# Will this change to a Trainium2 kernel pass its check?

The kernel runs 3 model parts in a row (pythia, phi, minicpm) on the 8 cores of one Trainium2 chip. It is written with Tile and Bass and kept as a source tree under src/, which a build step joins into one file. The check builds it, runs it in the instruction-level simulator with the race detector on, and compares the outputs with a reference. The source before the change passes.

## The change

~~~diff
--- a/src/common/exchange.py
+++ b/src/common/exchange.py
@@ -88,6 +88,17 @@
         for flow, pieces in sends:
             flow.pieces += len(pieces(0))
             self.told += len(pieces(0))
+    def probe(self, k, flow, there, here, junk, who=4):
+        self.sources += [here]
+        for arm in arms(self.tc, ENG.Pool):
+            if arm.rank == who:
+                self._send(flow, there[0:1, 0:1], here, arm, 0)
+            elif arm.rank == 0:
+                self.cc.wait_inc(flow.slot, arm.engines(who, 0), acquire=[there])
+        for arm in arms(self.tc, ENG.DVE):
+            if arm.rank == 0:
+                k.dve.tensor_copy(out=junk, in_=there)
+        self.probed = getattr(self, "probed", 0) + 1
     def all_to_root(self, flow, pieces, masks, arrived):
         self.sources += [here for _, here in pieces(0)]
         union = 0
--- a/src/pythia/down.py
+++ b/src/pythia/down.py
@@ -1,5 +1,5 @@
 from src.common import pipeline
-from src.common.base import CORES, OWN, P, PARTS, chunk_columns
+from src.common.base import CORES, F32, OWN, P, PARTS, chunk_columns
 from src.common.exchange import GatheredRows, Rows, hand_on
 from src.common.partials import pull
 from src.common.pe import accumulate
@@ -59,6 +59,8 @@
         done[hands.full, full + len(chunks)] = [k.wo[2], k.wdn[len(DOWN) - 1], k.mixT, k.mixR, *k.hid]
         done[hands.free, len(chunks)].append(part)
 def tell(k, i):
+    if i < 3:
+        k.xch.probe(k, k.xch.flow(), k.probe[i][:], k.part[i % 2][0:1, 0, 4, 0:2].bitcast(F32), k.pjunk[:])
     k.told[i] = k.xch.flow()
     k.xch.tell(k.told[i], k.part[i % 2][:])
 def mine(k, i):
@@ -81,8 +83,8 @@
     return k.rows_of[i].store(k.xch, k.sp, k.out[i * P : (i + 1) * P, :])
 def down(k):
     k.rows_of = [*(Rows(x[:]) for x in k.heir.x), *(GatheredRows(k, k.own, n) for n in range(NT - HANDED))]
-    shared = [mine(k, i) for i in range(NT)] + [rows.whole for rows in k.rows_of]
-    k.xch.open(shared, 3 * NT, own_barrier=True)
+    shared = [mine(k, i) for i in range(NT)] + [rows.whole for rows in k.rows_of] + [t[:] for t in k.probe]
+    k.xch.open(shared, 3 * NT + 3, own_barrier=True)
     project(k, 0)
     bias_sum(k, k.bias[:], k.bias16[:])
     k.told = {}
--- a/src/pythia/plan.py
+++ b/src/pythia/plan.py
@@ -42,6 +42,8 @@
     **{f"part{n}": held([P, CORES, PARTS, OW], "down end") for n in range(2)},
     **{f"mine{i}": held([P, OWN], "down end") for i in range(HANDED)},
     **{f"own{n}": held([P, OWN], "down end") for n in range(NT - HANDED)},
+    **{f"probe{n}": held([1, 1], "down end", F32) for n in range(3)},
+    "pjunk": held([1, 1], "down end", F32),
     "bias16": held([P, 2, OWN], "rest down"),
     "bias": held([P, OWN], "down end", F32),
     "xcols": held([P, NT, OWN], "rest end"),
~~~

## Review

The diff adds a probe in src/common/exchange.py that sends a single element from rank 4 to rank 0. How do the existing methods in that file send, wait and order their accesses, and which slots do they use?

~~~text
$ cat -n src/common/exchange.py | sed -n '1,80p'
1	from contextlib import contextmanager
2	from concourse import bass
3	from src.common.base import ALU, BF16, CORES, D, ENG, GROUPS, P
4	from src.common.order import free_of
5	from src.common.routes import arms
6	class Flow:
7	    def __init__(self, slot):
8	        self.slot = slot
9	        self.broadcast = 0
10	        self.pieces = 0
11	class Exchange:
12	    def __init__(self, tc, arena):
13	        self.tc, self.nc, self.arena, self.cc, self.ranks, self.triggers = tc, tc.nc, arena, None, {}, []
14	    def open(self, shared, flows, counted=1, own_barrier=False, pulled=()):
15	        self.collective = self.tc.collective(
16	            replica_groups=GROUPS, shared_outs=shared, shared_ins=pulled, sems=flows + counted,
17	            alternate_barrier_sems=own_barrier,
18	        )
19	        self.cc = self.collective.__enter__()
20	        self.slots = list(self.cc.sems)
21	        self.spare = [self.slots.pop() for _ in range(counted)]
22	        self.sent = self.spare.pop() if counted else None
23	        self.triggers, self.sources, self.told, self.counted = [], [], 0, 0
24	    def close(self):
25	        assert not self.slots, "flows of the block that nothing uses"
26	        for view in self.sources:
27	            self.arena.check_view(view)
28	        self.collective.__exit__(None, None, None)
29	    @contextmanager
30	    def block(self, shared, flows, **kind):
31	        self.open(shared, flows, **kind)
32	        yield self
33	        self.close()
34	    def flow(self):
35	        return Flow(self.slots.pop(0))
36	    def _broadcast(self, flow, there, here, **word):
37	        flow.broadcast += self.cc.remote_dma_broadcast_einops(
38	            there, here, remote_sem=flow.slot, local_sem=self.sent, **word
39	        )
40	        self.triggers.append(self.cc.last_trigger)
41	        self.sources.append(here)
42	        self.counted += 1
43	    def scatter(self, flow, there, here, word, **sizes):
44	        self._broadcast(flow, there, here, rearrange=word, sizes=sizes)
45	    def gather(self, flow, there, here, word, **sizes):
46	        self._broadcast(flow, there, here, repeat=word, sizes=sizes)
47	    def arrive(self, flow, *buffers, pool=False):
48	        self.cc.wait_inc(flow.slot, flow.broadcast, acquire=list(buffers), block_collective=pool)
49	    def tell(self, flow, here):
50	        flow.broadcast = self.cc.remote_sem_update_broadcast(flow.slot, release_for_reading=[here]).ins.remote_sem_inc()
51	    def hear(self, flow):
52	        self.cc.wait_inc(flow.slot, flow.broadcast, block_collective=True)
53	    def pull(self, flow, there, here, word):
54	        read = self.cc.remote_dma_broadcast_einops(there, here, remote_sem=flow.slot, reduce=word, op=ALU.add)
55	        self.cc.wait_inc(flow.slot, read, acquire_for_writing=[here])
56	    def reader(self, inst):
57	        return free_of(self.tc, inst, self.triggers, "the arrivals cover the data")
58	    def _send(self, flow, there, here, arm, target, counted=True):
59	        self.cc.remote_dma(
60	            there, here, remote_sem=flow.slot, local_sem=self.sent if counted else None, pid=arm.chip[target].pnc,
61	            routing_id=arm.chip[target].rid, dma_engine_mask=arm.mask(arm.rank, target),
62	        )
63	    def swap(self, flow, there, here, shared):
64	        for arm in arms(self.tc, ENG.Pool):
65	            other = arm.rank ^ 1
66	            self._send(flow, there(arm.rank), here(arm.rank), arm, other)
67	            self.cc.wait_inc(flow.slot, arm.engines(other, arm.rank), acquire=[shared])
68	    def give(self, flow, there, here, gives):
69	        for arm in arms(self.tc, ENG.Pool):
70	            other = arm.rank ^ 1
71	            if gives(arm.rank):
72	                self._send(flow, there, here, arm, other, counted=False)
73	            else:
74	                self.cc.wait_inc(flow.slot, arm.engines(other, arm.rank), acquire=[there])
75	    def to_root(self, sends, arrived=(), last=False):
76	        self.sources += [here for _, pieces in sends for _, here in pieces(0)]
77	        for arm in arms(self.tc, ENG.Pool):
78	            for flow, pieces in sends if arm.rank else ():
79	                for there, here in pieces(arm.rank):
80	                    self._send(flow, there, here, arm, 0)
~~~

Lines 6 to 80 showed that _send (lines 58 to 62) names self.sent as its local semaphore when counted, that tell at 50 is a separate broadcast update, and that self.counted rises at line 42. Who waits on the sent semaphore, and with which count of increments?

~~~text
$ cat -n src/common/exchange.py | sed -n '75,150p'
75	    def to_root(self, sends, arrived=(), last=False):
76	        self.sources += [here for _, pieces in sends for _, here in pieces(0)]
77	        for arm in arms(self.tc, ENG.Pool):
78	            for flow, pieces in sends if arm.rank else ():
79	                for there, here in pieces(arm.rank):
80	                    self._send(flow, there, here, arm, 0)
81	            if arm.rank == 0:
82	                for flow, buffers in arrived:
83	                    pieces = flow.pieces + sum(len(to(0)) for of, to in sends if of is flow)
84	                    self.cc.wait_inc(flow.slot, pieces * arm.arrivals(), acquire=buffers)
85	            if last:
86	                told = self.told + sum(len(to(0)) for _, to in sends)
87	                self._settle(told * arm.engines(arm.rank, 0) if arm.rank else 0)
88	        for flow, pieces in sends:
89	            flow.pieces += len(pieces(0))
90	            self.told += len(pieces(0))
91	    def all_to_root(self, flow, pieces, masks, arrived):
92	        self.sources += [here for _, here in pieces(0)]
93	        union = 0
94	        for mask in masks:
95	            union |= mask
96	        for arm in arms(self.tc, ENG.Pool):
97	            root = arm.chip[0]
98	            transfers = [
99	                bass.RemoteDMATransfer(
100	                    dma_engine_mask=mask, srcs=[bass.Src(here)],
101	                    dsts=[bass.Dst(there, rid=root.rid, pnc=root.pnc, write_sem=flow.slot.sem)],
102	                )
103	                for mask, (there, here) in zip(masks, pieces(arm.rank))
104	            ]
105	            self.cc.remote_dma_fused(transfers, local_sem=self.sent)
106	            if arm.rank == 0:
107	                self.cc.wait_inc(flow.slot, CORES * sum(mask.bit_count() for mask in masks), acquire=[arrived])
108	            self._settle((self.told * arm.engines(arm.rank, 0) if arm.rank else 0) + union.bit_count())
109	    def settle_broadcasts(self):
110	        assert not self.told
111	        count = self.counted * self.nc.gpsimd.remote_dma_broadcast_local_sem_inc
112	        self.cc.wait_inc(self.sent, count, acquire_for_writing=self.sources)
113	        self.sent, self.sources, self.counted = self.spare.pop(), [], 0
114	    def _settle(self, told):
115	        count = self.counted * self.nc.gpsimd.remote_dma_broadcast_local_sem_inc + told
116	        self.cc.wait_inc(self.sent, count, acquire_for_writing=self.sources, block_collective=True)
117	    def rank(self, queue):
118	        if queue not in self.ranks:
119	            self.ranks[queue] = queue.partition_id()
120	        return self.ranks[queue]
121	    def store(self, queue, out, here, row=None):
122	        return queue.dma_start(out=out, in_=here, cond=self.rank(queue) == 0, max_dma_last_dim=row)
123	def all_to_all(k, there, here, word, pool=False, **sizes):
124	    flow = k.xch.flow()
125	    k.xch.scatter(flow, there, here, word, **sizes)
126	    k.xch.arrive(flow, there, pool=pool)
127	def all_gather(k, whole, parts, word):
128	    flow = k.xch.flow()
129	    for there, here in parts:
130	        k.xch.gather(flow, there, here, word)
131	    k.xch.arrive(flow, whole)
132	def hand_on(k, flow, x, mine, pool=False):
133	    k.xch.gather(flow, x.rearrange("p (r f) -> p r f", r=CORES), mine, "R p f -> S p R f")
134	    k.xch.arrive(flow, x, pool=pool)
135	class Rows:
136	    def __init__(self, whole):
137	        self.whole = whole
138	        self.slots = whole.rearrange("p (r f) -> p r f", r=CORES)
139	    def store(self, xch, queue, out):
140	        return xch.store(queue, out, self.whole, row=2048)
141	class GatheredRows(Rows):
142	    def __init__(self, k, tiles, n):
143	        super().__init__(k.nc.dram_tensor(f"{k.NAME}_rows{n}", [P, D], BF16)[:, :])
144	        self.tiles, self.n = tiles, n
145	    @property
146	    def mine(self):
147	        return self.tiles[self.n][:]
148	    def pieces(self, a, b):
149	        return lambda rank: [(self.slots[:, rank, a:b], self.mine[:, a:b])]
150	    def keep(self, queue, there=None, here=None):
~~~

The diff also touches src/pythia/down.py. In what order do project, tell, mine and the part tiles run there, and is the source tile of the probe written before and overwritten after it?

~~~text
$ cat -n src/pythia/down.py | sed -n '1,80p'
1	from src.common import pipeline
2	from src.common.base import CORES, OWN, P, PARTS, chunk_columns
3	from src.common.exchange import GatheredRows, Rows, hand_on
4	from src.common.partials import pull
5	from src.common.pe import accumulate
6	from src.common.reduce import bias_sum
7	from src.common.routes import pe_arms
8	from src.pythia.attention import owns_rest
9	from src.pythia.config import DOWN, HANDED, NF, NT, OW, SECTIONS
10	def down_matmuls(k, acc, i, c):
11	    ts = slice(i * P, (i + 1) * P)
12	    columns = lambda rows: chunk_columns(rows, c)
13	    hid = lambda f: (k.hid[f][:, ts], columns(DOWN.of(k.wdn, f)))
14	    accumulate(k, acc, [(k.mixT[:, j, ts], columns(k.wo[j][:])) for j in range(2)], last=False)
15	    accumulate(k, acc, [hid(f) for f in range(NF - 1)], first=False, last=False)
16	    for rank in pe_arms(k.nc):
17	        if owns_rest(rank, i):
18	            accumulate(k, acc, [(k.mixR[:, ts], columns(k.wo[2][:]))], first=False, last=False)
19	    return accumulate(k, acc, [hid(NF - 1)], first=False)
20	def project(k, section):
21	    first, to = SECTIONS[section]
22	    tiles = [k.bank("down", [P, CORES, OW], at=[section, n]) for n in range(2)]
23	    out = []
24	    for n, m in enumerate(range(first, to)):
25	        (i, c), acc = divmod(m, PARTS), tiles[n % 2][:]
26	        part = k.part[i % 2]
27	        products = lambda acc=acc, i=i, c=c: down_matmuls(k, acc, i, c)
28	        finished = [part] if c == PARTS - 1 or m == to - 1 else []
29	        finished += [tiles[n % 2]] if n + 2 >= to - first else []
30	        out.append((products, acc, part[:, :, c, :], finished))
31	    pipeline.run_rounding(k, f"down{section}", out, 2, whole=[*k.wdn, *k.wo, k.mixT, k.mixR, *k.hid])
32	def project_last(k):
33	    first, to = SECTIONS[-1]
34	    bank = lambda n: k.bank("down", [P, CORES, OW], at=[len(SECTIONS) - 1, n])
35	    chunks = [(bank(n), m % PARTS) for n, m in enumerate(range(first, to))]
36	    i, done, full, hands = first // PARTS, {}, 0, k.hands
37	    tokens, part = slice(i * P, (i + 1) * P), k.part[i % 2]
38	    def products(features, weights, start=False, stop=False):
39	        return [k.pe.matmul(acc[:], features, chunk_columns(weights, c), start=start, stop=stop) for acc, c in chunks]
40	    with k.tc.tile_critical(name="down_last", done=done):
41	        steps = [(k.mixT[:, j, tokens], k.wo[j][:]) for j in range(2)]
42	        steps += [(k.hid[f][:, tokens], DOWN.of(k.wdn, f)) for f in range(NF)]
43	        free = {0: k.wo[0], 1: k.wo[1]} | {b + 1: k.wdn[n] for n, (_, b) in enumerate(DOWN.cuts)}
44	        for n, (features, weights) in enumerate(steps[:-1]):
45	            *_, last = products(features, weights, start=n == 0)
46	            if n in free:
47	                last.then_inc(hands.full, 1)
48	                full += 1
49	                done[hands.full, full] = [free[n]]
50	        for rank in pe_arms(k.nc):
51	            if owns_rest(rank, i):
52	                products(k.mixR[:, tokens], k.wo[2][:])
53	        for inst in products(*steps[-1], stop=True):
54	            inst.then_inc(hands.full, 1)
55	        for n, (acc, c) in enumerate(chunks):
56	            k.act.wait_ge(hands.full, full + n + 1)
57	            k.copy("a", part[:, :, c, :], acc[:]).then_inc(hands.free, 1)
58	            done[hands.free, n + 1] = [acc]
59	        done[hands.full, full + len(chunks)] = [k.wo[2], k.wdn[len(DOWN) - 1], k.mixT, k.mixR, *k.hid]
60	        done[hands.free, len(chunks)].append(part)
61	def tell(k, i):
62	    k.told[i] = k.xch.flow()
63	    k.xch.tell(k.told[i], k.part[i % 2][:])
64	def mine(k, i):
65	    return k.mine[i][:] if i < HANDED else k.rows_of[i].mine
66	def sum_tile(k, i):
67	    out, letter = mine(k, i), "v" if i < HANDED else "p"
68	    k.xch.hear(k.told[i])
69	    pull(k, k.xch.flow(), out, k.part[i % 2])
70	    k.add(letter, k.work[:], out, k.bias[:])
71	    k.add(letter, out, k.work[:], k.xcols[:, i])
72	def leave(k, i, **last):
73	    rows, flow = k.rows_of[i], k.xch.flow()
74	    if i < HANDED:
75	        hand_on(k, flow, rows.whole, mine(k, i))
76	        store(k, i)
77	    else:
78	        rows.keep(k.pool)
79	        k.xch.to_root([(flow, rows.pieces(0, OWN))], [(flow, [rows.whole])], **last)
80	def store(k, i):
~~~

The settle wait at exchange.py line 116 counts broadcasts plus told; the probe passes 0 as target and leaves counted at True, so line 60 gives it self.sent as local semaphore, and its source sits in sources. In down.py, sum_tile at 66 hears and pulls a part tile. Open hazards: the probe read against a later part overwrite, arrival against reuse, counts on the slots, Pool order, placement of new tiles. What sequence does the rest of down.py set?

~~~text
$ cat -n src/pythia/down.py | sed -n '80,140p'
80	def store(k, i):
81	    return k.rows_of[i].store(k.xch, k.sp, k.out[i * P : (i + 1) * P, :])
82	def down(k):
83	    k.rows_of = [*(Rows(x[:]) for x in k.heir.x), *(GatheredRows(k, k.own, n) for n in range(NT - HANDED))]
84	    shared = [mine(k, i) for i in range(NT)] + [rows.whole for rows in k.rows_of]
85	    k.xch.open(shared, 3 * NT, own_barrier=True)
86	    project(k, 0)
87	    bias_sum(k, k.bias[:], k.bias16[:])
88	    k.told = {}
89	    tell(k, 0)
90	    sum_tile(k, 0)
91	    leave(k, 0)
92	    tell(k, 1)
93	def second(k):
94	    sum_tile(k, 1)
95	    leave(k, 1)
96	def third(k):
97	    project(k, 1)
98	    tell(k, 2)
99	def fifth(k):
100	    project_last(k)
101	    tell(k, 3)
102	def sixth(k):
103	    sum_tile(k, 2)
104	    leave(k, 2)
105	def end(k):
106	    sum_tile(k, 3)
107	    leave(k, 3, last=True)
108	    k.xch.close()
109	def store_last(k):
110	    for i in (2, 3):
111	        store(k, i)
~~~

The probe puts its send in the Pool arm of rank 4 and its wait in that of rank 0. Which lines of src hold pull, arms, engines and free_of, and what do the values of SECTIONS and PARTS come to?

~~~text
$ grep -rnE 'def pull|def arms|def engines|def arrivals|def free_of|SECTIONS|PARTS =|HANDED =|OW =|NT =|def mask|def held|def check_view' src
src/pythia/down.py:9:from src.pythia.config import DOWN, HANDED, NF, NT, OW, SECTIONS
src/pythia/down.py:21:    first, to = SECTIONS[section]
src/pythia/down.py:33:    first, to = SECTIONS[-1]
src/pythia/down.py:34:    bank = lambda n: k.bank("down", [P, CORES, OW], at=[len(SECTIONS) - 1, n])
src/pythia/config.py:4:NT = T // P
src/pythia/config.py:12:OW = CW // CORES
src/pythia/config.py:23:HANDED = 2
src/pythia/config.py:24:SECTIONS = ((0, 10), (10, 15), (15, NT * PARTS))
src/common/partials.py:3:def pull(k, flow, own, partial):
src/common/base.py:16:PARTS = 5
src/common/arena.py:22:def held(shape, life, dtype=BF16, bufs=1, follows=None):
src/common/arena.py:52:    def check_view(self, view):
src/common/order.py:5:def free_of(tc, inst, others, reason):
src/common/routes.py:7:    def mask(self, source, target):
src/common/routes.py:9:    def engines(self, source, target):
src/common/routes.py:11:    def arrivals(self, target=0):
src/common/routes.py:15:def arms(tc, *engines):
src/common/packing.py:90:def held_at(tiles, step):
src/common/exchange.py:53:    def pull(self, flow, there, here, word):
src/common/softmax.py:3:def mask_and_max(k, out, neg, scores, mask, scale):
src/common/softmax.py:7:def mask_block(k, scores, mask):
src/minicpm/config.py:12:ROW = C + ROT
src/minicpm/config.py:25:GATE_ROW = 2400
src/minicpm/layer.py:37:    def arrivals(self):
~~~

PARTS is 5 (base.py line 16) and the sections cover chunks 0 to 9, then 10 to 14, then the last ones, so part 0 is probed at tiles 0 and 2 and project 1 writes part 0 again. down.py takes three slots per tile, 12 in all, and the diff adds three. The probe sends from rank 4 to rank 0 with the mask of its arm and waits for arm.engines(who, 0). Do mask and engines in src/common/routes.py agree for that pair of ranks?

~~~text
$ cat -n src/common/routes.py | sed -n '1,60p'
1	from concourse import libnrt
2	from src.common.base import CORES, NODE_CORES
3	class Arm:
4	    def __init__(self, logical, address):
5	        self.rank = logical % CORES
6	        self.chip = [address[logical - self.rank + r] for r in range(CORES)]
7	    def mask(self, source, target):
8	        return libnrt.get_dma_mask_from_physical(self.chip[source].phys, self.chip[target].phys)
9	    def engines(self, source, target):
10	        return self.mask(source, target).bit_count()
11	    def arrivals(self, target=0):
12	        return sum(self.engines(r, target) for r in range(CORES) if r != target)
13	def addresses():
14	    return {arm.logical: arm.pa for arm in (libnrt.ArmIdentity(n, n=NODE_CORES) for n in range(NODE_CORES))}
15	def arms(tc, *engines):
16	    address = addresses()
17	    for arm in tc.SwitchCoreId(list(engines), n=NODE_CORES):
18	        yield Arm(arm.logical, address)
19	def pe_arms(nc):
20	    for arm in nc.tensor.switch_core_id(n=NODE_CORES):
21	        yield arm.logical % CORES
~~~

engines in routes.py is the bit count of the mask for the same pair. The probe adds a remote_dma with self.sent as local_sem, and its source joins self.sources. Which lines of lib define remote_dma, wait_inc, remote_sem_update_broadcast and how a source is released?

~~~text
$ grep -rnE 'def (remote_dma|wait_inc|remote_sem_update_broadcast|remote_dma_broadcast_einops|collective|last_trigger|block_collective)|local_sem is None|release_for_reading|acquire_for_writing' lib/concourse
(library or docs, not printed)
~~~

The grep pointed to tile.py lines 629 to 801. What does a wait_inc order for buffers in acquire and acquire_for_writing?

~~~text
$ cat -n lib/concourse/tile.py | sed -n '612,691p'
(library or docs, not printed)
~~~

In exchange.py line 58 the fifth argument is target, so the 0 of the probe is the target and counted stays True. The probe raises self.sent and, per tile.py lines 632 to 648, Tile tracks no completion of its source. What do the docs say about how the detector judges semaphore counts and unordered DMA reads?

~~~text
$ grep -rnE 'semaphore race|SemaphoreRace|[Dd]ata race|race detector|different increments|local_sem' docs
(library or docs, not printed)
~~~

The grep of lib pointed to the signal verb at tile.py 1256: which accesses does a release for reading wait for, a send with a local semaphore included?

~~~text
$ cat -n lib/concourse/tile.py | sed -n '1218,1290p'
(library or docs, not printed)
~~~

The tell names the part in release_for_reading, so what this core wrote to the part before comes ahead of the signal (tile.py 1230 to 1232); whether ring order covers the probe's read is open. self.sent gets E extra increments per probe on rank 4 that the last settle wait does not count. The docs pages on DMA may state the rule for a wait below the number of increments in flight. Which lines under the Trainium docs speak of partial counts and several DMAs on one semaphore?

~~~text
$ grep -rnE 'partial (count|completion)|several DMAs|SemaphoreRace|in flight.*semaphore|semaphore.*in flight|intermediate value|out of order' docs/trainium-docs
(library or docs, not printed)
~~~

The result did not show the ring rule; line 152 of the DMA page comes closest: if a second DMA raises the semaphore of a first one that has not ended, increments from engines of the second can complete the count before the first has fully landed. The ring question stays open: whether a later descriptor on the same queue and engine proves the probe read. Which lines of the DMA page say what a ring prefix proves?

~~~text
$ grep -rnE 'remote_dma.*(ring|engine|order)|ring.*(order|prefix|proves)|[Rr]ings? .*in order|same ring' docs/trainium-docs/engines/05-dma-engines.md
(library or docs, not printed)
~~~

The DMA page showed at line 425 that, within one queue of one engine, once a later descriptor completes, earlier ones have finished reading, though not necessarily writing. Whether the engines of the tell and the pull cover those of the probe was not shown. What does the check report for the uncounted increments on the sent slot?

## Verdict

1. The change adds three one-element sends from rank 4 to rank 0, before tell(0), tell(1) and tell(2). In exchange.py 58 the fifth argument is target, so counted stays True and line 60 makes each probe raise self.sent on rank 4 by E, the bit count of its mask (routes.py 9-10).
2. Before, leave(k, 3, last=True) settled exactly: lines 86-87 and 115-116 wait for the broadcasts plus told times E. The probes add nothing to told or counted; the new field probed is not in that sum. Rank 4 therefore receives 3E increments more than its wait counts, which can stand in for those of the last to_root sends. The DMA page, line 152, describes a like effect for two unfinished DMAs that raise the same semaphore. This fires, likely as a semaphore race.
3. The probe read of part 0 against project(1), which writes part 0 again: a send with a local semaphore has its completion untracked (tile.py 632-648). The pull wait (exchange.py 55) follows the tell issued behind the probe, and ring order (DMA page 425) likely covers the read. The engines were not read, so this stays open, with less weight.
4. Arrival on rank 0: the same mask gives E increments on a fresh slot, and the wait acquires there before the DVE copy.
5. Slots: 12 used plus 3 match open. The lane limit and the packing of the tiny tiles were not read and stay open, with low weight.

Forecast: semaphore race.

## The check

~~~text
tile_stack_pythia_phi_minicpm_b.py: 48 modules, 2729 lines
E   concourse.bass_interp.WorkerRaceCondition: Worker process crashed during simulation: 5 (exit code 1)
E   Worker 5 raised bass_rust.SemaphoreRace: Pool (I-13499) waits for semaphore $111 collective_0_88 >= 64, which can be met by Pool (I-3931) (incremented it to 24), Pool (I-3987) (incremented it to 40), Pool (I-3991) (incremented it to 48), Pool (I-4059) (incremented it to 64) and also by Pool (I-3991) (incremented it to 48), Pool (I-4059) (incremented it to 64), Pool (I-5116) (incremented it to 72), Pool (I-5235) (incremented it to 80), Pool (I-6117) (incremented it to 88): on hardware the wait may pass after either.
1 failed
~~~

## Finding the cause

The run on worker 5, which is core 4, names a Pool wait for 64 that increments up to 88 can also meet, a surplus of 24. Do the lines of exchange.py from 145 on show what keep sends?

~~~text
$ cat -n src/common/exchange.py | sed -n '145,185p'
145	    k.xch.arrive(flow, x, pool=pool)
146	class Rows:
147	    def __init__(self, whole):
148	        self.whole = whole
149	        self.slots = whole.rearrange("p (r f) -> p r f", r=CORES)
150	    def store(self, xch, queue, out):
151	        return xch.store(queue, out, self.whole, row=2048)
152	class GatheredRows(Rows):
153	    def __init__(self, k, tiles, n):
154	        super().__init__(k.nc.dram_tensor(f"{k.NAME}_rows{n}", [P, D], BF16)[:, :])
155	        self.tiles, self.n = tiles, n
156	    @property
157	    def mine(self):
158	        return self.tiles[self.n][:]
159	    def pieces(self, a, b):
160	        return lambda rank: [(self.slots[:, rank, a:b], self.mine[:, a:b])]
161	    def keep(self, queue, there=None, here=None):
162	        there = self.slots[:, 0, 0 : self.mine.shape[-1]] if there is None else there
163	        queue.dma_start(out=there, in_=self.mine if here is None else here)
~~~

Which lines of src broadcast through scatter, gather, all_to_all, all_gather, hand_on, give or remote sends?

~~~text
$ grep -rnE '\.scatter\(|\.gather\(|all_to_all\(|all_gather\(|hand_on\(|\.give\(|\.swap\(|to_root\(|counted=|\.probe\(' src
src/pythia/down.py:63:        k.xch.probe(k, k.xch.flow(), k.probe[i][:], k.part[i % 2][0:1, 0, 4, 0:2].bitcast(F32), k.pjunk[:])
src/pythia/down.py:77:        hand_on(k, flow, rows.whole, mine(k, i))
src/pythia/down.py:81:        k.xch.to_root([(flow, rows.pieces(0, OWN))], [(flow, [rows.whole])], **last)
src/pythia/attention.py:53:    with k.xch.block([k.mixR[:]], 1, counted=0, own_barrier=True) as xch:
src/pythia/attention.py:55:        xch.swap(xch.flow(), there, here, k.mixR[:])
src/common/exchange.py:14:    def open(self, shared, flows, counted=1, own_barrier=False, pulled=()):
src/common/exchange.py:58:    def _send(self, flow, there, here, arm, target, counted=True):
src/common/exchange.py:72:                self._send(flow, there, here, arm, other, counted=False)
src/common/exchange.py:75:    def to_root(self, sends, arrived=(), last=False):
src/common/exchange.py:102:    def all_to_root(self, flow, pieces, masks, arrived):
src/common/exchange.py:134:def all_to_all(k, there, here, word, pool=False, **sizes):
src/common/exchange.py:136:    k.xch.scatter(flow, there, here, word, **sizes)
src/common/exchange.py:138:def all_gather(k, whole, parts, word):
src/common/exchange.py:141:        k.xch.gather(flow, there, here, word)
src/common/exchange.py:143:def hand_on(k, flow, x, mine, pool=False):
src/common/exchange.py:144:    k.xch.gather(flow, x.rearrange("p (r f) -> p r f", r=CORES), mine, "R p f -> S p R f")
src/phi/down.py:70:        k.xch.scatter(flow, k.recvx[:, n, :], here, "R p S n -> S (R p) n")
src/phi/layer.py:65:    k.xch.open(arrivals, TT + 2 + TT + TT + k.heir.FLOWS, counted=2, pulled=[t[:] for t in k.partial])
src/phi/attention.py:48:    k.xch.give(k.rest_flows[tt], rest[REST:P], rest[0:REST], lambda rank: not owns_rest(rank, tt))
src/phi/out.py:6:def to_root(k, tt):
src/phi/out.py:9:    k.xch.to_root([(k.root[tt], rows.pieces(0, NL))], [(k.root[tt], [rows.whole])])
src/phi/out.py:23:    hand_on(k, k.xch.flow(), k.heir.x[:], xs, pool=True)
src/phi/out.py:35:    to_root(k, tt)
src/minicpm/mix.py:22:    all_gather(k, k.mrecv[:], [(k.mrecv[:], k.mixrow[0::8, :])], "R p f -> S (R p) f")
src/minicpm/mix.py:53:    all_gather(k, flat(k.x2t[:]), [(flat(k.x2t[:]), flat(k.x2s[0::2]))], "R p f -> S (R p) f")
src/minicpm/front.py:69:    all_to_all(k, there[:], here[:], "R (S i) f -> S (R i) f", i=BL, **how)
src/minicpm/ffn.py:65:    all_to_all(k, k.precv[:], k.psend[:], "R p S f -> S p R f")
src/minicpm/ffn.py:72:    k.xch.all_to_root(k.xch.flow(), pieces, OUT_ENGINES, k.orow[:])
~~~

Which source lines and instruction kinds does check.log attach to the instructions I-13499, I-3931, I-3987, I-3991, I-4059, I-5116, I-5235 and I-6117?

~~~text
$ grep -rnE 'I-(13499|3931|3987|3991|4059|5116|5235|6117)|exchange.py' check.log
30:bass_rust.SemaphoreRace: Pool (I-13499) waits for semaphore $111 collective_0_88 >= 64, which can be met by Pool (I-3931) (incremented it to 24), Pool (I-3987) (incremented it to 40), Pool (I-3991) (incremented it to 48), Pool (I-4059) (incremented it to 64) and also by Pool (I-3991) (incremented it to 48), Pool (I-
45:E   Worker 5 raised bass_rust.SemaphoreRace: Pool (I-13499) waits for semaphore $111 collective_0_88 >= 64, which can be met by Pool (I-3931) (incremented it to 24), Pool (I-3987) (incremented it to 40), Pool (I-3991) (incremented it to 48), Pool (I-4059) (incremented it to 64) and also by Pool (I-3991) (incremented
~~~

The log did not name source lines for the instructions; the grep showed one call of the probe, at down.py line 63, and give as an existing point-to-point send with counted=False. The surplus is 88 minus 64, so 24, and the last steps are 8 each. Does a probe outside the sent slot pass?

Worker 5, core 4, reports that its Pool wait for collective_0_88 at 64 can be met by different increments, since the slot climbs to 88. The surplus of 24 is three times 8, matching the three probes of down.py line 63 if each send uses 8 engines, which the last three steps of 8 in the message suggest. In exchange.py the probe calls _send with 0 as target and the default counted=True, so line 60 puts it on self.sent. The final wait of leave(k, 3, last=True) adds self.counted and self.told, and the probe raises neither; its own counter, probed, is not in the sum. The added _send line set it off: the wait can pass with probe increments in place of those of the sends it should cover.

~~~diff
--- a/src/common/exchange.py
+++ b/src/common/exchange.py
@@ -92,7 +92,7 @@
         self.sources += [here]
         for arm in arms(self.tc, ENG.Pool):
             if arm.rank == who:
-                self._send(flow, there[0:1, 0:1], here, arm, 0)
+                self._send(flow, there[0:1, 0:1], here, arm, 0, counted=False)
             elif arm.rank == 0:
                 self.cc.wait_inc(flow.slot, arm.engines(who, 0), acquire=[there])
         for arm in arms(self.tc, ENG.DVE):
~~~

The sent slot of core 4 should stop at 64, the count that the wait names, and Tile should track the probe reads with its own completion semaphore, which also orders later writes of the part tiles. The check likely passes, with a few extra waits on Pool.

~~~text
tile_stack_pythia_phi_minicpm_b.py: 48 modules, 2729 lines
Relative error of output 0 in the simulator: 4.075e-03
Relative error of output 1 in the simulator: 5.974e-03
Relative error of output 2 in the simulator: 7.534e-03
1 passed
~~~

## Why

In src/common/exchange.py the probe called _send with counted left at True, so on rank 4 each probe raised self.sent. The final wait on it, set by to_root and _settle, is computed from self.counted and self.told, and the probe raised neither. Probe increments could therefore stand in for those that the wait covers. The run shows this: SemaphoreRace on worker 5, core 4, at a Pool wait for collective_0_88 >= 64, with increments up to 88. The surplus of 24 fits three probes of 8 each. With counted=False the check passed. The runs do not isolate whether the probe's read of the part tile lacked an order before that edit.

What failed was a send that raised self.sent without entering the count of the final wait on it; what held was the same send kept off that semaphore.

Read before the verdict: src/common/exchange.py:1-80, src/common/exchange.py:75-150, src/pythia/down.py:1-80, src/pythia/down.py:80-140, src/common/routes.py:1-60, lib/concourse/tile.py:612-691, lib/concourse/tile.py:1218-1290.
